# Will this change to a Trainium2 kernel pass its check?

The kernel runs 3 model parts in a row (internlm, longf, tinymoe) on the 8 cores of one Trainium2 chip. It is written with Tile and Bass and kept as a source tree under src/, which a build step joins into one file. The check builds it, runs it in the instruction-level simulator with the race detector on, and compares the outputs with a reference. The source before the change passes.

## The change

~~~diff
--- a/src/common/memory.py
+++ b/src/common/memory.py
@@ -3,6 +3,8 @@
 WEIGHTS2 = CONSTANTS_END
 X_OWN = WEIGHTS2 + 23_040
 Y_ALL = X_OWN + 2560
+FIRST = Y_ALL + 8192
+OWN_ROWS = FIRST + 4096
 BIASES = Y_ALL + 5 * 4096
 WORK = BIASES + 1792
 WORK_END = END
--- a/src/common/stream.py
+++ b/src/common/stream.py
@@ -8,7 +8,7 @@
     src: Any
     queue: str = "sync"
 class Stream:
-    def __init__(self, tc, marks, ring=12, soft=3):
+    def __init__(self, tc, marks, ring=12, soft=6):
         self.tc, self.nc, self.marks, self.count = tc, tc.nc, marks, 0
         self.hard = cycle([tc.alloc_semaphore(f"stream_{n}") for n in range(ring)])
         self.soft = cycle([tc.alloc_semaphore(f"soft_{n}") for n in range(soft)])
--- a/src/internlm/attention.py
+++ b/src/internlm/attention.py
@@ -4,6 +4,7 @@
 from src.common.types import BF16, F32, P
 from src.internlm.config import HEAD, QUERIES, SCALE, TILES
 BANK_TILES = 4
+LATER = (0, TILES - 1)
 def score(k, plan, i, g):
     ring = k.pairs if i < BANK_TILES else k.wide
     out = ring.take("score", [P, i + 1, P], F32)
@@ -13,30 +14,32 @@
         k.nc.tensor.matmul(out[:, first:last, :], lhsT=query, rhs=keys[:, first:last, :], start=True, stop=last <= i)
     chain(k.nc, out[:, i, :], [(k.consts.ident[:], k.consts.upto[:])], start=False)
     return out
+def score_heads(k, plan, i):
+    plan.scores[i] = [score(k, plan, i, g)[:].rearrange("t j r -> t (j r)") for g in range(QUERIES)]
 def begin_weights(k, plan, i):
-    scores = [score(k, plan, i, g)[:].rearrange("t j r -> t (j r)") for g in range(QUERIES)]
     tiles = plan.weighted[i] = [plan.weights.take() for _ in range(QUERIES)]
     flat = [t[:].rearrange("t j r -> t (j r)")[:, : (i + 1) * P] for t in tiles]
     plan.scored[i] = flat, plan.small.take()[:]
-    exponents(k.nc, flat, scores, SCALE, plan.scored[i][1])
+    exponents(k.nc, flat, plan.scores[i], SCALE, plan.scored[i][1])
 def end_weights(k, plan, i):
     normalize(k.nc, *plan.scored[i])
 def weigh(k, plan, i):
+    score_heads(k, plan, i)
     begin_weights(k, plan, i)
     end_weights(k, plan, i)
-def flip_weights(k, plan, i):
+def flip_weights(k, plan, i, engines=("dve", "act")):
     count = i + 1
     turned = plan.weightsT.take()
-    turns = k.pairs if count == TILES else k.turns
-    for g, engine in enumerate(("dve", "act")):
-        bank = turns.take("turn", [P, count, P], BF16)
+    for g, engine in enumerate(engines):
+        bank = (k.flips if i in LATER else k.turns).take("turn", [P, count, P], BF16)
         flip(k.nc, bank, [plan.weighted[i][g][:, j, :] for j in range(count)], k.consts.ident)
         copy(k.nc, engine, turned[:, :count, g, :], bank[:])
     plan.weighted[i] = turned
-def mix_values(k, link, plan, i):
-    out = (k.sums if i == TILES - 1 else k.mixes).take("mix", [HEAD, QUERIES, P], F32)
+def mix_values(k, plan, i):
+    out = (k.sums if i in LATER else k.mixes).take("mix", [HEAD, QUERIES, P], F32)
     chain(k.nc, out[:], [(plan.v[:, j, :], plan.weighted[i][:, j]) for j in range(i + 1)])
-    mix = plan.mix.take()
-    copy(k.nc, "act", mix[:], out[:])
-    link.gather(plan.mix_all[i][:], mix[:], "R e g t -> S e R g t")
+    plan.mixed[i] = plan.mix.take()
+    copy(k.nc, "act", plan.mixed[i][:], out[:])
+def gather_heads(link, plan, i):
+    link.gather(plan.mix_all[i][:], plan.mixed[i][:], "R e g t -> S e R g t")
 
--- a/src/internlm/loads.py
+++ b/src/internlm/loads.py
@@ -2,10 +2,10 @@
 from src.common.types import P
 from src.internlm.config import ANGLE_PARTS, CHUNKS, QUERIES, STEPS, TILES, WEIGHTS
 from src.internlm.tokens import far_columns, near_columns
-def projection_loads(k, plan, c):
+def projection_loads(k, plan, c, weights):
     size = STEPS // CHUNKS
-    for (name, _), tile in zip(WEIGHTS, plan.w[c]):
-        src = k.ins[f"internlm_{name}"][:, :].rearrange("(p s) n -> p s n", s=STEPS)
+    for w in weights:
+        tile, src = plan.w[c][w], k.ins[f"internlm_{WEIGHTS[w][0]}"][:, :].rearrange("(p s) n -> p s n", s=STEPS)
         yield Load(tile, tile[:], src[:, c * size : (c + 1) * size, :])
 def angle_loads(k, plan, part):
     rows = slice(ANGLE_PARTS[part][0] * P, (ANGLE_PARTS[part][-1] + 1) * P)
@@ -15,11 +15,13 @@
     x = [Load(plan.x[i], plan.x[i][:], k.ins["internlm_x"][i * P : (i + 1) * P, :]) for i in range(TILES)]
     yield Load(plan.gain_row, plan.gain_row[:], k.ins["internlm_g_a"][:].unsqueeze(0), "scalar")
     yield x[0]
-    yield from projection_loads(k, plan, 0)
+    yield from projection_loads(k, plan, 0, (1, 2))
     yield x[1]
+    yield from projection_loads(k, plan, 1, (1, 2))
     yield from angle_loads(k, plan, 0)
-    yield from projection_loads(k, plan, 1)
     yield x[2]
+    yield from projection_loads(k, plan, 0, (0,))
+    yield from projection_loads(k, plan, 1, (0,))
     yield from angle_loads(k, plan, 1)
     yield from x[3:]
 def output_loads(k, plan, core):
--- a/src/internlm/output.py
+++ b/src/internlm/output.py
@@ -13,7 +13,7 @@
 def own_first(plan):
     return plan.y_far[:, TILES * FAR_COLUMNS :]
 def project_near(k, link, plan, i):
-    out = project_columns(k, k.outputs, plan, i, plan.w_near, plan.x_near[:, i, :])
+    out = project_columns(k, k.outputs if i else k.lone, plan, i, plan.w_near, plan.x_near[:, i, :])
     if i == 0:
         copy(k.nc, "act", own_first(plan), out[:])
         return
@@ -21,7 +21,7 @@
     copy(k.nc, "dve", y[:], out[:])
     link.gather(plan.y_near[i][:], y[:], "R t c -> S t R c")
 def project_far(k, plan, i):
-    out = project_columns(k, k.far, plan, i, plan.w_far, plan.x_far[:, i, :])
+    out = project_columns(k, k.far if i else k.lone, plan, i, plan.w_far, plan.x_far[:, i, :])
     copy(k.nc, "act", own_far(plan, i), out[:])
 def send_far(link, plan):
     plan.landed = link.to_first([plan.far[:, :, :]], [(lambda rank: plan.far[rank, :, :], plan.y_far[:])])
--- a/src/internlm/plan.py
+++ b/src/internlm/plan.py
@@ -1,5 +1,5 @@
 from src.common.arena import A, B, C, D, Ring
-from src.common.memory import GATHERED, WORK, WORK_END, X_OWN, Y_ALL
+from src.common.memory import FIRST, GATHERED, WORK, WORK_END, X_OWN, Y_ALL
 from src.common.types import BF16, CORES, F32, P
 from src.internlm.config import ANGLE_PARTS, CHUNKS, FAR_COLUMNS, HEAD, NEAR_COLUMNS, PACK, QUERIES, STEPS, TILES, TURNED, WEIGHTS, WIDTH
 class Plan:
@@ -7,13 +7,13 @@
         a = k.arena
         tiles = range(TILES)
         self.x = [a.sbuf("x", [P, WIDTH], BF16, C + 4096 * i, "load-attn1") for i in tiles]
-        size, at, self.w = STEPS // CHUNKS, C + 20_480, []
-        for c in range(CHUNKS):
-            self.w.append([])
-            for name, width in WEIGHTS:
-                self.w[c].append(a.sbuf(name, [P, size, width], BF16, at, "load-attn1"))
-                at += size * width * 2
+        s, self.w = k.area(C + 20_480, C + 36_864), [[None] * len(WEIGHTS) for _ in range(CHUNKS)]
+        for w in (1, 2, 0):
+            for c in range(CHUNKS):
+                name, width = WEIGHTS[w]
+                self.w[c][w] = s.take(name, [P, STEPS // CHUNKS, width], BF16, "load-attn1" if w else "load-attn2")
         self.xT = Ring(a, "xT", [P, STEPS, P], BF16, D, 2, "attn1")
+        self.first_xT = a.sbuf("first_xT", [P, STEPS, P], BF16, FIRST, "attn1-attn2")
         self.mix_all = [a.sbuf("mix_all", [P, CORES, QUERIES, P], BF16, GATHERED + 4096 * i, "load-proj1") for i in tiles]
         s = k.area(D + 28_672, D + 36_864)
         self.w_near = s.take("w_near", [P, CORES, QUERIES, NEAR_COLUMNS], BF16, "load-proj1")
@@ -37,6 +37,7 @@
         ]
         self.root = s.take("root", [P, TILES], F32, "load-attn1")
         self.mean_square = s.take("mean_square", [P, TILES], F32, "load-attn1")
+        self.squares = s.take("squares", [P, 2], F32, "load-attn1")
         self.raw = s.ring("raw", [P, TURNED, HEAD], BF16, 1, "attn1")
         self.qk = s.ring("qk", [P, TURNED, HEAD], BF16, 1, "attn1")
         self.part = s.ring("part", [P, 2, TURNED, HEAD], BF16, 1, "attn1")
@@ -46,7 +47,8 @@
         self.weightsT = s.ring("weightsT", [P, TILES, QUERIES, P], BF16, 1, "attn1")
         self.small = s.ring("small", [P, 4, QUERIES], F32, 4, "attn1")
         self.mix = s.ring("mix", [P, QUERIES, P], BF16, 3, "attn1")
-        self.scaled, self.flipped, self.projected, self.heads, self.scored, self.weighted = {}, {}, {}, {}, {}, {}
+        self.scaled, self.flipped, self.projected, self.raws, self.heads = {}, {}, {}, {}, {}
+        self.scores, self.scored, self.weighted, self.mixed = {}, {}, {}, {}
     def angles_of(self, i):
         part = next(n for n, tiles in enumerate(ANGLE_PARTS) if i in tiles)
         return [t[:, i - ANGLE_PARTS[part][0], :] for t in self.angles[part]]
--- a/src/internlm/qkv.py
+++ b/src/internlm/qkv.py
@@ -1,37 +1,45 @@
 from src.common.evac import copy, scaled
 from src.common.pe import flip
 from src.common.types import ALU, BF16, F32, P
-from src.internlm.config import CHUNKS, HEAD, QKV, STEPS, TURNED
-def project(k, plan, i, steps):
-    if steps[0] == 0:
-        plan.projected[i] = k.heads.take("qkv", [P, QKV], F32)
-    out, xT, size = plan.projected[i], plan.flipped[i], STEPS // CHUNKS
-    for s in steps:
-        at = 0
-        for tile in plan.w[s // size]:
-            width = tile.shape[-1]
-            start, stop = (s, at) == (0, 0), s == STEPS - 1 and at + width == QKV
-            rhs = tile[:, s % size, :]
-            k.nc.tensor.matmul(out[:, at : at + width], lhsT=xT[:, s, :], rhs=rhs, start=start, stop=stop, skip_group_check=True)
-            at += width
-def turn_heads(k, plan, i):
-    nc = k.nc
-    root, qkv = plan.root[:, i : i + 1], plan.projected[i]
-    raw, part, qk = plan.raw.take(), plan.part.take(), plan.qk.take()
-    scaled(nc, "act", raw[:].rearrange("t h e -> t (h e)"), qkv[:, 0 : TURNED * HEAD], root)
-    scaled(nc, "act", plan.v[:, i, :], qkv[:, TURNED * HEAD :], root)
-    pairs, straight, crossed, out = (t.rearrange("t h (two e) -> t h two e", two=2) for t in (raw[:], part[:, 0], part[:, 1], qk[:]))
+from src.internlm.config import CHUNKS, HEAD, QKV, QUERIES, STEPS, TURNED, WEIGHTS
+QUERY, KEY = range(QUERIES), range(QUERIES, TURNED)
+SIZE = STEPS // CHUNKS
+def spot(weight):
+    at = sum(width for _, width in WEIGHTS[:weight])
+    return slice(at, at + WEIGHTS[weight][1])
+def open_bank(k, plan, i):
+    plan.projected[i] = k.heads.take("qkv", [P, QKV], F32)
+def project(k, plan, i, chunk, weights, start, stop):
+    out, xT = plan.projected[i], plan.flipped[i]
+    for n in range(SIZE):
+        for w in weights:
+            first, last = (n, w) == (0, weights[0]), (n, w) == (SIZE - 1, weights[-1])
+            rhs = plan.w[chunk][w][:, n, :]
+            lhsT = xT[:, chunk * SIZE + n, :]
+            k.nc.tensor.matmul(out[:, spot(w)], lhsT=lhsT, rhs=rhs, start=start and first, stop=stop and last, skip_group_check=True)
+def scale_heads(k, plan, i, heads=range(TURNED)):
+    some, root, qkv = slice(heads[0], heads[-1] + 1), plan.root[:, i : i + 1], plan.projected[i]
+    raw = plan.raws[i] = plan.raw.take()
+    wide = qkv[:, heads[0] * HEAD : (heads[-1] + 1) * HEAD]
+    scaled(k.nc, "act", raw[:, some].rearrange("t h e -> t (h e)"), wide, root)
+    if heads[-1] == KEY[0]:
+        scaled(k.nc, "act", plan.v[:, i, :], qkv[:, TURNED * HEAD :], root)
+def turn_heads(k, plan, i, heads=range(TURNED)):
+    nc, count, some = k.nc, len(heads), slice(heads[0], heads[-1] + 1)
+    raw, part, qk = plan.raws[i], plan.part.take(), plan.qk.take()
+    views = (raw[:, some], part[:, 0, some], part[:, 1, some], qk[:, some])
+    pairs, straight, crossed, out = (t.rearrange("t h (two e) -> t h two e", two=2) for t in views)
     cos, sin = plan.angles_of(i)
-    cos = cos.unsqueeze(1).unsqueeze(1).to_broadcast([P, TURNED, 2, HEAD // 2])
-    sin = sin.unsqueeze(1).to_broadcast([P, TURNED, HEAD // 2])
+    cos = cos.unsqueeze(1).unsqueeze(1).to_broadcast([P, count, 2, HEAD // 2])
+    sin = sin.unsqueeze(1).to_broadcast([P, count, HEAD // 2])
     nc.vector.tensor_tensor(straight, pairs, cos, ALU.mult)
     for half in range(2):
         nc.vector.tensor_tensor(crossed[:, :, half, :], pairs[:, :, 1 - half, :], sin, ALU.mult)
     for half, op in enumerate((ALU.subtract, ALU.add)):
         nc.vector.tensor_tensor(out[:, :, half, :], straight[:, :, half, :], crossed[:, :, half, :], op)
     plan.heads[i] = qk
-def flip_heads(k, plan, i):
-    bank = k.flips.take("flip", [P, TURNED, P], BF16)
-    flip(k.nc, bank, [plan.heads[i][:, h, :] for h in range(TURNED)], k.consts.ident)
-    copy(k.nc, "dve", plan.qkT[:, i], bank[:])
+def flip_heads(k, plan, i, heads=range(TURNED)):
+    bank = k.flips.take("flip", [P, len(heads), P], BF16)
+    flip(k.nc, bank, [plan.heads[i][:, h, :] for h in heads], k.consts.ident)
+    copy(k.nc, "dve", plan.qkT[:, i, heads[0] : heads[-1] + 1], bank[:])
 
--- a/src/internlm/tokens.py
+++ b/src/internlm/tokens.py
@@ -18,14 +18,21 @@
 def scale_tokens(k, plan, i):
     plan.scaled[i] = plan.xg.take()
     k.nc.vector.tensor_tensor(plan.scaled[i][:], plan.x[i][:], plan.gain[:], ALU.mult)
+def square_half(k, plan, i, half):
+    columns = slice(half * WIDTH // 2, (half + 1) * WIDTH // 2)
+    mean_square(k.nc, plan.squares[:, half : half + 1], plan.x[i][:, columns], WIDTH, plan.junk.take()[:, columns])
+def add_squares(k, plan, i, core):
+    k.nc.gpsimd.tensor_tensor(plan.mean_square[:, i : i + 1], plan.squares[:, 0:1], plan.squares[:, 1:2], ALU.add)
+    roots(k, plan, i, core)
 def statistics(k, plan, i, core):
-    one = slice(i, i + 1)
-    mean_square(k.nc, plan.mean_square[:, one], plan.x[i][:], WIDTH, plan.junk.take()[:])
-    inverse_root(k.nc, plan.root[:, one], plan.mean_square[:, one], EPS, k.consts.half[:])
+    mean_square(k.nc, plan.mean_square[:, i : i + 1], plan.x[i][:], WIDTH, plan.junk.take()[:])
+    roots(k, plan, i, core)
+def roots(k, plan, i, core):
+    inverse_root(k.nc, plan.root[:, i : i + 1], plan.mean_square[:, i : i + 1], EPS, k.consts.half[:])
     k.nc.gpsimd.tensor_copy(plan.x_near[:, i, :], plan.x[i][:, near_columns(core)])
     k.nc.gpsimd.tensor_copy(plan.x_far[:, i, :], plan.x[i][:, far_columns(core)])
 def flip_tokens(k, plan, i):
-    xT = plan.flipped[i] = plan.xT.take()
+    xT = plan.flipped[i] = plan.xT.take() if i else plan.first_xT
     blocks = plan.scaled[i][:].rearrange("t (p s) -> t s p", s=STEPS)
     for half, engine in enumerate(("dve", "act")):
         bank = k.flips.take("flip", [P, HALF, P], BF16)
--- a/src/longf/plan.py
+++ b/src/longf/plan.py
@@ -1,5 +1,5 @@
 from src.common.arena import D
-from src.common.memory import BIASES, EARLY, GATHERED, LATE, WEIGHTS2, WORK, WORK_END, X_OWN, Y_ALL
+from src.common.memory import BIASES, EARLY, GATHERED, LATE, OWN_ROWS, WEIGHTS2, WORK, WORK_END, X_OWN
 from src.common.types import BF16, CORES, F32, P
 from src.longf.config import HALF, HEADS, HIDDEN_STEPS, NEAR, NEAR_OWN, NEAR_TILES, OWN, QKV, ROWS, STEPS, TILES, TOKENS, WIDTH
 class Plan:
@@ -26,11 +26,11 @@
         s = k.area(WORK, WORK_END - 1760)
         self.mix = s.take("mix2", [P, TOKENS], BF16, "attn2-ffn2")
         self.mix_all = s.take("mix2_all", [P, CORES, OWN], BF16, "attn2-ffn2")
-        self.near_wide = s.ring("near_wide", [NEAR, WIDTH], BF16, 1, "crit2")
         self.scored, self.weighted, self.flipped = {}, {}, {}
     def _near(self, k):
         s = k.area(LATE, LATE + 24_576)
         self.xT = s.ring("x2T", [P, STEPS, P], BF16, 2, "attn2-crit2")
+        self.near_wide = s.ring("near_wide", [NEAR, WIDTH], BF16, 1, "crit2")
         self.near_mix = s.take("near_mix", [P, NEAR], BF16, "attn2-crit2")
         self.near_mix_all = s.take("near_mix_all", [P, CORES, NEAR], BF16, "attn2-crit2")
         self.near_mask = s.take("near_mask", [NEAR, NEAR_TILES * P], BF16, "attn2-crit2")
@@ -44,10 +44,10 @@
         s = k.area(D + 1536, D + 3520)
         self.norms = s.take("norms", [P, 2, HALF], BF16, "attn2-ffn2")
         self.params = s.take("params", [P, 2 * STEPS + 1, 8], F32, "attn2-ffn2")
-        s = k.area(WORK_END - 1760, WORK_END)
+        s = k.area(WORK_END - 1760, WORK_END - 160)
         self.scratch = s.ring("scratch2", [P, 24], F32, 2, "crit2-ffn2")
     def _own(self, k):
-        s = k.area(X_OWN, Y_ALL)
+        s = k.area(OWN_ROWS, OWN_ROWS + 2048)
         self.total = s.take("total2", [P, STEPS, OWN], BF16, "ffn2")
         self.midT = s.take("mid2T", [P, STEPS, OWN], BF16, "ffn2")
         s = k.area(WEIGHTS2, WEIGHTS2 + 4608)
--- a/src/schedule.py
+++ b/src/schedule.py
@@ -9,7 +9,6 @@
 from src.internlm import output as output1
 from src.internlm import qkv as qkv1
 from src.internlm import tokens as tokens1
-from src.internlm.config import STEPS as STEPS1
 from src.internlm.config import TILES as TILES1
 from src.internlm.plan import Plan as Plan1
 from src.longf import attention as attention2
@@ -25,8 +24,7 @@
 from src.tinymoe import tokens as tokens3
 from src.tinymoe.pipeline import Pipeline
 from src.tinymoe.plan import Plan as Plan3
-QUARTER = STEPS1 // 4
-LATER_SENDS = 13
+LATER_SENDS = 14
 class Schedule:
     def __init__(self, k):
         self.k = k
@@ -46,23 +44,43 @@
     def begin(self):
         self.load(loads1.first_loads(self.k, self.one))
         self.core, self.pool_core = self.k.nc.sync.partition_id(), self.k.nc.gpsimd.partition_id()
-        self.connect([t[:] for t in self.one.mix_all[:-1] + [self.one.y_near[i] for i in (1, 2, 3)]], 2 * TILES1 - 3, spare=LATER_SENDS)
+        self.connect([t[:] for t in self.one.mix_all[1:-1] + [self.one.y_near[i] for i in (1, 2, 3)]], 2 * TILES1 - 4, spare=LATER_SENDS)
     def internlm(self):
         k, p = self.k, self.one
+        def kv(i, c):
+            if c == 0:
+                qkv1.open_bank(k, p, i)
+            qkv1.project(k, p, i, c, (1, 2), c == 0, (i, c) == (0, 1))
+        def q(i, c):
+            if (i, c) == (0, 0):
+                qkv1.open_bank(k, p, i)
+            qkv1.project(k, p, i, c, (0,), (i, c) == (0, 0), c == 1)
         return {
             "load_w_o": lambda: self.load(loads1.output_loads(k, p, self.pool_core)),
             "stats": lambda i: tokens1.statistics(k, p, i, self.pool_core),
+            "square": lambda i, half: tokens1.square_half(k, p, i, half),
+            "add_squares": lambda i: tokens1.add_squares(k, p, i, self.pool_core),
             "flip": lambda i: tokens1.flip_tokens(k, p, i),
             "spread_gain": lambda: tokens1.spread_gain(k, p),
             "scale": lambda i: tokens1.scale_tokens(k, p, i),
-            "project": lambda i, q: qkv1.project(k, p, i, range(q * QUARTER, (q + 1) * QUARTER)),
+            "kv": kv,
+            "q": q,
+            "raise_heads": lambda i: qkv1.scale_heads(k, p, i),
+            "raise_key": lambda: qkv1.scale_heads(k, p, 0, qkv1.KEY),
+            "raise_query": lambda: qkv1.scale_heads(k, p, 0, qkv1.QUERY),
             "turn": lambda i: qkv1.turn_heads(k, p, i),
+            "turn_key": lambda: qkv1.turn_heads(k, p, 0, qkv1.KEY),
+            "turn_query": lambda: qkv1.turn_heads(k, p, 0, qkv1.QUERY),
+            "flip_key": lambda: qkv1.flip_heads(k, p, 0, qkv1.KEY),
+            "flip_query": lambda: qkv1.flip_heads(k, p, 0, qkv1.QUERY),
             "flip_heads": lambda i: qkv1.flip_heads(k, p, i),
             "weigh": lambda i: attention1.weigh(k, p, i),
             "begin_weights": lambda i: attention1.begin_weights(k, p, i),
             "end_weights": lambda i: attention1.end_weights(k, p, i),
-            "flip_weights": lambda i: attention1.flip_weights(k, p, i),
-            "mix": lambda i: attention1.mix_values(k, self.link, p, i),
+            "flip_weights": lambda i, *engines: attention1.flip_weights(k, p, i, engines or ("dve", "act")),
+            "score": lambda i: attention1.score_heads(k, p, i),
+            "mix": lambda i: (attention1.mix_values(k, p, i), i and attention1.gather_heads(self.link, p, i)),
+            "send_first": lambda: attention1.gather_heads(self.link, p, 0),
             "near_out": lambda i: output1.project_near(k, self.link, p, i),
             "far_out": lambda i: output1.project_far(k, p, i),
             "send_far": lambda: output1.send_far(self.link, p),
@@ -72,8 +90,8 @@
     def longf(self):
         k, p = self.k, self.two
         def near_links():
-            arrivals = (p.near_mix_all, p.near_parts, p.near_out_rows, self.one.mix_all[-1], self.one.y_near[4])
-            self.connect([t[:] for t in arrivals], 5, "near")
+            arrivals = (p.near_mix_all, p.near_parts, p.near_out_rows, self.one.mix_all[-1], self.one.y_near[4], self.one.mix_all[0])
+            self.connect([t[:] for t in arrivals], 6, "near")
         def last_links():
             arrivals = (p.mix_all, p.midT_all, *p.parts, self.three.parts, self.three.y_all)
             self.connect([*(t[:] for t in arrivals), self.one.far[:, :, :]], 8, "last")
--- a/src/score.py
+++ b/src/score.py
@@ -10,8 +10,20 @@
 spread_gain = step("spread_gain")
 scale = step("scale")
 load_w_o = step("load_w_o")
-project = step("project")
+kv = step("kv")
+q = step("q")
+raise_heads = step("raise_heads")
+raise_key = step("raise_key")
+raise_query = step("raise_query")
 turn = step("turn")
+turn_key = step("turn_key")
+turn_query = step("turn_query")
+flip_key = step("flip_key")
+flip_query = step("flip_query")
+score = step("score")
+square = step("square")
+add_squares = step("add_squares")
+send_first = step("send_first")
 flip_heads = step("flip_heads")
 weigh = step("weigh")
 flip_weights = step("flip_weights")
@@ -63,14 +75,13 @@
 load_lower = step("load_lower")
 INTERNLM = (
     spread_gain(), wake(20), scale(0), flip(0), stats(0), load_biases(), load_rows(),
-    project(0, 0), project(0, 1), scale(1), flip(1), stats(1), scale(2), project(0, 2), project(0, 3), turn(0), load_w_o(), stats(2),
-    load_heads(), project(1, 0), project(1, 1), flip(2), project(1, 2), scale(3), flip_heads(0), weigh(0), project(1, 3),
-    turn(1), stats(3),
-    project(2, 0), project(2, 1), flip_heads(1), flip_weights(0), flip(3), weigh(1), mix(0), project(2, 2), scale(4),
-    project(2, 3), turn(2), stats(4), late_consts(),
-    project(3, 0), flip_heads(2), flip_weights(1), project(3, 1), mix(1), weigh(2), flip(4), project(3, 2), project(3, 3),
-    turn(3), flip_weights(2), project(4, 0), flip_heads(3), mix(2), weigh(3), project(4, 1), project(4, 2), project(4, 3),
-    flip_weights(3), turn(4), mix(3), near_out(1), flip_heads(4), begin_weights(4), near_out(2), end_weights(4), near_out(3),
+    kv(0, 0), scale(1), flip(1), stats(1), kv(0, 1), raise_key(), turn_key(), scale(2), load_w_o(), load_heads(),
+    kv(1, 0), kv(1, 1), flip_key(), flip(2), stats(2), q(1, 0), q(1, 1), scale(3), raise_heads(1), turn(1), kv(2, 0),
+    flip(3), stats(3), kv(2, 1), flip_heads(1), q(2, 0), score(1), begin_weights(1), q(2, 1), raise_heads(2), end_weights(1), turn(2),
+    kv(3, 0), late_consts(), kv(3, 1), flip_weights(1), scale(4), q(3, 0), flip_heads(2), mix(1), q(3, 1), raise_heads(3),
+    score(2), begin_weights(2), turn(3), square(4, 0), flip(4), flip_heads(3), end_weights(2), score(3), flip_weights(2, "act", "act"),
+    begin_weights(3), kv(4, 0), mix(2), kv(4, 1), end_weights(3), flip_weights(3), square(4, 1), add_squares(4), q(4, 0), mix(3), q(4, 1),
+    raise_heads(4), turn(4), near_out(1), flip_heads(4), score(4), begin_weights(4), near_out(2), end_weights(4), near_out(3),
 )
 CROSSING = (
     links(0), near_consts(), flip2(0), project2(0), flip2(1), flip_heads2(0), project2(1), flip2(2), mark(1),
@@ -78,19 +89,19 @@
 )
 LONGF = (
     near_attend(0), mix(4), near_attend(1), near(0), warm(2), near_attend(2), near_attend(3),
-    flip_rows(), weigh2(0), mark(2), load_small(), load_lift(0, 1, after=2), load_lift(1, after=2), near_out(4),
+    flip_rows(), weigh2(0), mark(2), load_small(), load_lift(0, 1, after=2), load_lift(1, after=2), q(0, 0), q(0, 1), raise_query(), turn_query(),
+    near_out(4),
     near(1), far_out(3), near(2), far_out(2), near(3), near(4), near(5), near(6), mark_sent(4), load_lower(0, after=4),
-    weigh2(1), merge_gains(), far_out(4),
-    near(7), far_out(0), near(8), mark_sent(3), flip2(3), project2(3), load_lift(2, after=3), flip_heads2(3), near_out(0),
-    load_own(),
+    flip_query(), score(0), merge_gains(), begin_weights(0), far_out(4), end_weights(0), flip_weights(0), mix(0),
+    near(7), near(8), send_first(), mark_sent(3), flip2(3), project2(3), load_lift(2, after=3), flip_heads2(3), weigh2(1), load_own(),
 )
 TINYMOE = (
     flip3(), keep3(), far_out(1), links(1), weigh2(2), lift(0, 0), flip_weights2(0), lift(0, 1), mix2(0), flip_weights2(1), weigh2(3),
     lift(0, 2), mix2(1), flip_weights2(2), lift(0, 3), mix2(2), flip_weights2(3), lift(1, 0), mix2(3), own(0), load_lower(1), load_lift(3),
-    load_lower(2), scales(), send_far(), lift(1, 1), lift(1, 2), factors(), gate(0), lift(1, 3), gate(1),
+    load_lower(2), scales(), lift(1, 1), lift(1, 2), factors(), gate(0), lift(1, 3), gate(1),
     spread_norm(0), spread_norm(1), lower(0), lift(2, 0), lift(2, 1), own(1), lift(2, 2), lift(2, 3), own(2), mark_sent(6),
-    load_lower(3, after=6), load_lift(4), load_lower(4), gate(2), lower(1), expert(3), own_lift(0), own_lift(1), own_lift(2),
-    lower(3), own_lower(0), own_lower(1), own_lower(2), own(3), own_lower(3), own_lower(4), own_lower(5), own(4),
+    load_lower(3, after=6), load_lift(4), load_lower(4), gate(2), lower(1), expert(3), far_out(0), near_out(0), send_far(), own_lift(0), own_lift(1),
+    own_lift(2), lower(3), own_lower(0), own_lower(1), own_lower(2), own(3), own_lower(3), own_lower(4), own_lower(5), own(4),
     store_near(1, 2, 3, 4), store_far(), lift(4), gate(4), own(5), lower(4), finish(0), own(6), own(7), finish(1), finish(2),
 )
 
--- a/src/tinymoe/plan.py
+++ b/src/tinymoe/plan.py
@@ -33,10 +33,11 @@
         self.yT = d.take("yT", [P, source, TOKENS], BF16, "moe-moe2")
         self.squares = d.take("squares", [P, source, TOKENS], BF16, "moe")
         self.hidden = k.area(D, D + 1536).ring("hidden3", [P, HIDDEN_STEPS, TOKENS], BF16, 2, "moe-moe2")
+        s = k.area(WORK_END - 160, WORK_END)
         self.gain_raw = s.take("gain3", [P, STEPS // 2, 2], BF16, "attn2-moe2")
         self.merged = s.take("merged", [P, 2, STEPS], F32, "attn2-moe2")
         self.gates = s.take("gates", [TOKENS, EXPERTS], BF16, "attn2-moe2")
-        s = k.area(GATHERED, GATHERED + 10_240)
+        s = k.area(GATHERED + 4096, GATHERED + 12_288)
         self.parts = s.take("parts3", [TOKENS, CORES, COLUMNS], BF16, "ffn2-out")
         self.y_all = s.take("y3_all", [TOKENS, CORES, COLUMNS], BF16, "ffn2-out")
         self.total = s.take("total3", [TOKENS, COLUMNS], BF16, "ffn2-out")
~~~

## Review

This read asks how the arena in src/common/arena.py ties a tensor's address to a lifetime name.

~~~text
$ cat -n src/common/arena.py | sed -n '1,64p'
1	from math import prod
2	from src.common.types import BYTES
3	SLOT = 36_864
4	A, B, C, D = (n * SLOT for n in range(4))
5	SMALL = 4 * SLOT
6	END = 212_800
7	BANK = 2048
8	PHASES = ("load", "attn1", "proj1", "attn2", "crit2", "ffn2", "moe", "moe2", "out")
9	def size_of(shape, dtype):
10	    return -(-prod(shape[1:]) * BYTES[dtype] // 32) * 32
11	class Arena:
12	    def __init__(self, tc, stack):
13	        self.pool = stack.enter_context(tc.sbuf_pool(name="arena", bufs=1))
14	        self.banks = stack.enter_context(tc.psum_pool(name="banks", bufs=1))
15	        self.spots = []
16	        self.count = 0
17	    def fresh(self, name):
18	        self.count += 1
19	        return f"{name}_{self.count}"
20	    def claim(self, name, at, size, life):
21	        first, last = (PHASES.index(x) for x in (life.split("-") * 2)[:2])
22	        assert at % 32 == 0 and at + size <= END, (name, at, size)
23	        for other, lo, hi, since, until in self.spots:
24	            clash = at < hi and lo < at + size and first <= until and since <= last
25	            assert not clash, f"{name} and {other} share bytes"
26	        self.spots.append((name, at, at + size, first, last))
27	    def put(self, name, shape, dtype, at):
28	        label = self.fresh(name)
29	        return self.pool.tile(list(shape), dtype, name=label, tag=label, offset=at)
30	    def sbuf(self, name, shape, dtype, at, life):
31	        self.claim(name, at, size_of(shape, dtype), life)
32	        return self.put(name, shape, dtype, at)
33	    def psum(self, name, shape, dtype, bank):
34	        assert bank + -(-prod(shape[1:]) * BYTES[dtype] // BANK) <= 8, name
35	        label = self.fresh(name)
36	        return self.banks.tile(list(shape), dtype, name=label, tag=label, offset=bank * BANK)
37	class Area:
38	    def __init__(self, arena, start, end):
39	        self.arena, self.at, self.end = arena, start, end
40	    def _room(self, name, shape, dtype, count=1):
41	        at = self.at
42	        self.at += size_of(shape, dtype) * count
43	        assert self.at <= self.end, f"{name} ends at {self.at}, past {self.end}"
44	        return at
45	    def take(self, name, shape, dtype, life):
46	        return self.arena.sbuf(name, shape, dtype, self._room(name, shape, dtype), life)
47	    def ring(self, name, shape, dtype, count, life):
48	        return Ring(self.arena, name, shape, dtype, self._room(name, shape, dtype, count), count, life)
49	class Banks:
50	    def __init__(self, arena, banks, width=1):
51	        self.arena, self.places, self.turn = arena, banks[::width], 0
52	    def take(self, name, shape, dtype):
53	        bank = self.places[self.turn % len(self.places)]
54	        self.turn += 1
55	        return self.arena.psum(name, shape, dtype, bank)
56	class Ring:
57	    def __init__(self, arena, name, shape, dtype, at, count, life):
58	        self.arena, self.name, self.shape, self.dtype, self.at, self.count, self.turn = arena, name, list(shape), dtype, at, count, 0
59	        self.size = size_of(shape, dtype)
60	        arena.claim(name, at, self.size * count, life)
61	    def take(self):
62	        at = self.at + self.size * (self.turn % self.count)
63	        self.turn += 1
64	        return self.arena.put(self.name, self.shape, self.dtype, at)
~~~

The schedule decides which links a step uses. This read asks how connect, spare and the phases are laid out in src/schedule.py before the change.

~~~text
$ cat -n src/schedule.py | sed -n '1,80p'
1	from contextlib import ExitStack
2	from src import score
3	from src.common.exchange import exchange
4	from src.common.pe import keep_warm
5	from src.common.program import Program
6	from src.common.types import ENGINE, F32, P
7	from src.internlm import attention as attention1
8	from src.internlm import loads as loads1
9	from src.internlm import output as output1
10	from src.internlm import qkv as qkv1
11	from src.internlm import tokens as tokens1
12	from src.internlm.config import STEPS as STEPS1
13	from src.internlm.config import TILES as TILES1
14	from src.internlm.plan import Plan as Plan1
15	from src.longf import attention as attention2
16	from src.longf import loads as loads2
17	from src.longf import near, own
18	from src.longf import params as params2
19	from src.longf import qkv as qkv2
20	from src.longf import tokens as tokens2
21	from src.longf.plan import Plan as Plan2
22	from src.tinymoe import experts as experts3
23	from src.tinymoe import loads as loads3
24	from src.tinymoe import output as output3
25	from src.tinymoe import tokens as tokens3
26	from src.tinymoe.pipeline import Pipeline
27	from src.tinymoe.plan import Plan as Plan3
28	QUARTER = STEPS1 // 4
29	LATER_SENDS = 13
30	class Schedule:
31	    def __init__(self, k):
32	        self.k = k
33	        self.one, self.two, self.three = Plan1(k), Plan2(k), Plan3(k)
34	        self.links = ExitStack()
35	        self.link = self.mark = None
36	        self.steps = self.internlm() | self.longf() | self.tinymoe()
37	    def connect(self, outs, sends, stream=None, spare=0):
38	        self.links.close()
39	        self.link = self.links.enter_context(exchange(self.k.tc, outs, sends, stream, spare))
40	    def play(self, steps):
41	        for step in steps:
42	            self.mark = step.after
43	            self.steps[step.name](*step.numbers)
44	    def load(self, loads):
45	        self.k.stream.load(loads, self.mark)
46	    def begin(self):
47	        self.load(loads1.first_loads(self.k, self.one))
48	        self.core, self.pool_core = self.k.nc.sync.partition_id(), self.k.nc.gpsimd.partition_id()
49	        self.connect([t[:] for t in self.one.mix_all[:-1] + [self.one.y_near[i] for i in (1, 2, 3)]], 2 * TILES1 - 3, spare=LATER_SENDS)
50	    def internlm(self):
51	        k, p = self.k, self.one
52	        return {
53	            "load_w_o": lambda: self.load(loads1.output_loads(k, p, self.pool_core)),
54	            "stats": lambda i: tokens1.statistics(k, p, i, self.pool_core),
55	            "flip": lambda i: tokens1.flip_tokens(k, p, i),
56	            "spread_gain": lambda: tokens1.spread_gain(k, p),
57	            "scale": lambda i: tokens1.scale_tokens(k, p, i),
58	            "project": lambda i, q: qkv1.project(k, p, i, range(q * QUARTER, (q + 1) * QUARTER)),
59	            "turn": lambda i: qkv1.turn_heads(k, p, i),
60	            "flip_heads": lambda i: qkv1.flip_heads(k, p, i),
61	            "weigh": lambda i: attention1.weigh(k, p, i),
62	            "begin_weights": lambda i: attention1.begin_weights(k, p, i),
63	            "end_weights": lambda i: attention1.end_weights(k, p, i),
64	            "flip_weights": lambda i: attention1.flip_weights(k, p, i),
65	            "mix": lambda i: attention1.mix_values(k, self.link, p, i),
66	            "near_out": lambda i: output1.project_near(k, self.link, p, i),
67	            "far_out": lambda i: output1.project_far(k, p, i),
68	            "send_far": lambda: output1.send_far(self.link, p),
69	            "store_near": lambda *tiles: output1.store_near(k, p, tiles),
70	            "store_far": lambda: output1.store_far(k, self.link, p),
71	        }
72	    def longf(self):
73	        k, p = self.k, self.two
74	        def near_links():
75	            arrivals = (p.near_mix_all, p.near_parts, p.near_out_rows, self.one.mix_all[-1], self.one.y_near[4])
76	            self.connect([t[:] for t in arrivals], 5, "near")
77	        def last_links():
78	            arrivals = (p.mix_all, p.midT_all, *p.parts, self.three.parts, self.three.y_all)
79	            self.connect([*(t[:] for t in arrivals), self.one.far[:, :, :]], 8, "last")
80	        group = attention2.near_group()
~~~

Arena.claim refuses overlapping bytes whose phases meet, and connect closes the previous exchange before it opens one. This read asks which arrivals and emission order the rest of src/schedule.py sets.

~~~text
$ cat -n src/schedule.py | sed -n '80,159p'
80	        group = attention2.near_group()
81	        tile = attention2.tile_group
82	        near_steps = (
83	            lambda: near.begin_projection(k, p, self.one),
84	            lambda: near.end_projection(k, p),
85	            lambda: near.norm_mid(k, p),
86	            lambda: near.flip_mid(k, p),
87	            lambda: near.lift(k, p),
88	            lambda: near.begin_lower(k, p),
89	            lambda: near.lower(k, self.link, p),
90	            lambda: near.sum_parts(k, p),
91	            lambda: near.norm_sums(k, self.link, p),
92	        )
93	        near_attention = (
94	            lambda: attention2.score_heads(k, p, group),
95	            lambda: attention2.soften(k, p, group),
96	            lambda: attention2.flip_weights(k, p, group),
97	            lambda: (attention2.mix_values(k, p, group, p.near_mix[:]), attention2.gather_near(self.link, p)),
98	        )
99	        own_steps = (
100	            lambda: attention2.scatter_own(self.link, p),
101	            lambda: own.project(k, p),
102	            lambda: own.gather_mid(k, self.link, p),
103	            lambda: own.scatter_parts(self.link, p, 0),
104	            lambda: own.scatter_parts(self.link, p, 1),
105	            lambda: own.add(k, p),
106	            lambda: own.finish(k, p),
107	            lambda: own.send(self.link, p),
108	        )
109	        return {
110	            "mark": lambda n: k.marks.pass_by(k.nc.tensor, n),
111	            "mark_sent": lambda n: k.marks.pass_by(k.nc.gpsimd, n),
112	            "hold_sends": lambda n: k.marks.hold_sends(n),
113	            "late_consts": lambda: k.consts.late(),
114	            "wake": lambda n: keep_warm(k.nc, k.flips.take("warm", [P, P], F32)[:], k.consts.ident[:], n),
115	            "warm": lambda n, bank=0: keep_warm(k.nc, k.arena.psum("warm", [P, 512], F32, bank)[:], p.w_o[:, 0, 0:512], 2 * n),
116	            "near_consts": lambda: near.constants(k, p),
117	            "flip_rows": lambda: params2.flip_rows(k, p),
118	            "spread_norm": lambda n: own.spread_norm(k, p, n),
119	            "flip2": lambda j: tokens2.flip_tokens(k, p, self.one, j),
120	            "project2": lambda j: qkv2.project(k, p, j),
121	            "flip_heads2": lambda j: qkv2.flip_heads(k, p, j),
122	            "links": lambda n: (near_links, last_links)[n](),
123	            "load_heads": lambda: self.load(loads2.head_loads(k, p, self.pool_core)),
124	            "load_biases": lambda: self.load(loads2.bias_loads(k, p, self.core)),
125	            "load_rows": lambda: self.load(loads2.row_loads(k, p)),
126	            "load_own": lambda: loads2.load_own_rows(k, p, self.one),
127	            "weigh2": lambda j: attention2.weigh(k, p, tile(j)),
128	            "flip_weights2": lambda j: attention2.flip_weights(k, p, tile(j)),
129	            "mix2": lambda j: attention2.mix_values(k, p, tile(j), p.mix[:, j * 128 : (j + 1) * 128]),
130	            "near_attend": lambda n: near_attention[n](),
131	            "near": lambda n: near_steps[n](),
132	            "own": lambda n: own_steps[n](),
133	            "own_lift": lambda f: own.lift(k, p, f),
134	            "own_lower": lambda s: own.lower(k, p, s),
135	        }
136	    def tinymoe(self):
137	        k, p = self.k, self.three
138	        sums, hidden = {}, {}
139	        def lift(x, *quarters):
140	            for quarter in quarters or range(4):
141	                experts3.lift(k, p, x, quarter, sums.setdefault(x, []))
142	        def gate(x):
143	            hidden[x] = experts3.gate(k, p, x, sums[x])
144	        pipeline = Pipeline(k.tc)
145	        def step(x):
146	            hidden[x] = pipeline.step(k, p, x, hidden[x - 1], self.sums)
147	        def lower(x):
148	            if x == 0:
149	                self.sums = experts3.output_banks(k)
150	            experts3.lower(k, p, x, hidden[x], self.sums)
151	        last_steps = (
152	            lambda: (output3.partial(k, p, self.sums), output3.scatter(self.link, p)),
153	            lambda: output3.finish(k, self.link, p),
154	            lambda: self.link.collect(
155	                [self.two.landed, p.landed],
156	                lambda: (own.store_output(k, self.two), output3.store(k, p)),
157	                ENGINE.SP,
158	                ENGINE.Activation,
159	            ),
~~~

The exchange object holds the semaphores of every gather, and the change moves mix_all[0] to another exchange and raises spare. This read asks who increments and waits in src/common/exchange.py.

~~~text
$ cat -n src/common/exchange.py | sed -n '1,25p'
1	from contextlib import contextmanager
2	from src.common import first
3	from src.common.types import CHIP
4	class Exchange:
5	    def __init__(self, tc, handle, spare):
6	        self.tc, self.handle, self.used = tc, handle, spare
7	    def _send(self, out, src, **pattern):
8	        sem = self.handle.sems[self.used]
9	        self.used += 1
10	        got = self.handle.remote_dma_broadcast_einops(out, src, remote_sem=sem, **pattern)
11	        self.handle.wait_inc(sem, got, acquire=[out])
12	    def to_first(self, wholes, pairs):
13	        sem = self.handle.sems[self.used]
14	        self.used += 1
15	        return sem, first.send(self.tc, self.handle, sem, pairs), wholes
16	    def collect(self, received, store, *queues):
17	        first.collect(self.tc, self.handle, received, store, *queues)
18	    def gather(self, out, src, pattern, **sizes):
19	        self._send(out, src, repeat=pattern, sizes=sizes)
20	    def scatter(self, out, src, pattern, **sizes):
21	        self._send(out, src, rearrange=pattern, sizes=sizes)
22	@contextmanager
23	def exchange(tc, outs, sends, stream=None, spare=0):
24	    with tc.collective(replica_groups=CHIP, shared_outs=outs, sems=sends + spare, stream=stream) as handle:
25	        yield Exchange(tc, handle, spare)
~~~

The lives and offsets of the longf tensors decide which bytes they share. This read asks what src/longf/plan.py places where, and in which phases.

~~~text
$ cat -n src/longf/plan.py | sed -n '1,64p'
1	from src.common.arena import D
2	from src.common.memory import BIASES, EARLY, GATHERED, LATE, WEIGHTS2, WORK, WORK_END, X_OWN, Y_ALL
3	from src.common.types import BF16, CORES, F32, P
4	from src.longf.config import HALF, HEADS, HIDDEN_STEPS, NEAR, NEAR_OWN, NEAR_TILES, OWN, QKV, ROWS, STEPS, TILES, TOKENS, WIDTH
5	class Plan:
6	    def __init__(self, k):
7	        a = k.arena
8	        s = k.area(WEIGHTS2, X_OWN)
9	        self.w_qkv = s.take("w2_qkv", [P, STEPS, QKV], BF16, "load-attn2")
10	        self.w_o = s.take("w2_o", [P, STEPS, WIDTH], BF16, "load-ffn2")
11	        self.w_up = s.take("w2_up", [P, STEPS, HIDDEN_STEPS * P], BF16, "load-ffn2")
12	        self.w_down = s.take("w2_down", [P, HIDDEN_STEPS, WIDTH], BF16, "load-ffn2")
13	        s = k.area(BIASES, WORK)
14	        self.rows = s.take("rows", [ROWS, WIDTH], BF16, "load-ffn2")
15	        self.b_up = s.take("b_up", [HIDDEN_STEPS, P], BF16, "load-ffn2")
16	        self._attention(k)
17	        self._near(k)
18	        self._own(k)
19	    def _attention(self, k):
20	        s = k.area(EARLY, LATE)
21	        self.weights = s.ring("weights2", [P, 3, P], BF16, 4, "attn2-crit2")
22	        self.weightsT = s.ring("weights2T", [P, 3, P], BF16, 4, "attn2-crit2")
23	        self.small = s.ring("small2", [P, 4, HEADS], F32, 4, "attn2-crit2")
24	        self.qkv = s.take("qkv2", [P, TILES, QKV], BF16, "attn2-crit2")
25	        self.qkT = s.take("qk2T", [P, 2, TOKENS], BF16, "attn2-crit2")
26	        s = k.area(WORK, WORK_END - 1760)
27	        self.mix = s.take("mix2", [P, TOKENS], BF16, "attn2-ffn2")
28	        self.mix_all = s.take("mix2_all", [P, CORES, OWN], BF16, "attn2-ffn2")
29	        self.near_wide = s.ring("near_wide", [NEAR, WIDTH], BF16, 1, "crit2")
30	        self.scored, self.weighted, self.flipped = {}, {}, {}
31	    def _near(self, k):
32	        s = k.area(LATE, LATE + 24_576)
33	        self.xT = s.ring("x2T", [P, STEPS, P], BF16, 2, "attn2-crit2")
34	        self.near_mix = s.take("near_mix", [P, NEAR], BF16, "attn2-crit2")
35	        self.near_mix_all = s.take("near_mix_all", [P, CORES, NEAR], BF16, "attn2-crit2")
36	        self.near_mask = s.take("near_mask", [NEAR, NEAR_TILES * P], BF16, "attn2-crit2")
37	        self.picks = [s.take("pick", [P, NEAR], BF16, "attn2-crit2") for _ in range(2)]
38	        self.near_hidden = s.take("near_hidden", [P, HIDDEN_STEPS, NEAR], BF16, "crit2")
39	        self.near_midT = s.take("near_midT", [P, STEPS, NEAR], BF16, "crit2")
40	        self.near_parts = s.take("near_parts", [NEAR, WIDTH], BF16, "attn2-crit2")
41	        self.near_rows = s.take("near_rows", [NEAR_OWN, WIDTH], BF16, "crit2")
42	        self.near_out_rows = s.take("near_out_rows", [NEAR, WIDTH], BF16, "attn2-crit2")
43	        self.near_owners = s.take("near_owners", [NEAR, NEAR_OWN], BF16, "attn2-crit2")
44	        s = k.area(D + 1536, D + 3520)
45	        self.norms = s.take("norms", [P, 2, HALF], BF16, "attn2-ffn2")
46	        self.params = s.take("params", [P, 2 * STEPS + 1, 8], F32, "attn2-ffn2")
47	        s = k.area(WORK_END - 1760, WORK_END)
48	        self.scratch = s.ring("scratch2", [P, 24], F32, 2, "crit2-ffn2")
49	    def _own(self, k):
50	        s = k.area(X_OWN, Y_ALL)
51	        self.total = s.take("total2", [P, STEPS, OWN], BF16, "ffn2")
52	        self.midT = s.take("mid2T", [P, STEPS, OWN], BF16, "ffn2")
53	        s = k.area(WEIGHTS2, WEIGHTS2 + 4608)
54	        self.hidden = s.take("hidden2", [P, HIDDEN_STEPS, TOKENS], BF16, "ffn2-out")
55	        self.wide = s.take("wide2", [P, HALF], BF16, "ffn2-out")
56	        self.y = s.take("y2", [P, HALF], BF16, "ffn2-out")
57	        s = k.area(WEIGHTS2 + 4608, WEIGHTS2 + 13_824)
58	        self.part = [s.take("part2", [P, CORES, STEPS // 2, OWN], BF16, "moe") for _ in range(2)]
59	        s = k.area(GATHERED + 12_288, GATHERED + 20_480)
60	        self.midT_all = s.take("mid2T_all", [P, CORES, STEPS, OWN], BF16, "attn2-ffn2")
61	        self.x_own = s.take("x2_own", [P, HALF], BF16, "attn2-ffn2")
62	        self.eighth = s.take("b_down_eighth", [P, STEPS], F32, "attn2-ffn2")
63	        s = k.area(D + 28_672, D + 36_864)
64	        self.parts = [s.take("parts2", [P, CORES, STEPS // 2 * OWN], BF16, "attn2-ffn2") for _ in range(2)]
~~~

Open hazard: near_out(0) reads w_near after links(1) while parts2 shares D+28672. How does a collective treat shared_outs?

~~~text
$ grep -rnE shared_outs lib/concourse
(library or docs, not printed)
~~~

The grep pointed into lib/concourse/tile.py at lines 2329 to 2528, where collective handles shared_outs. The w_near question stays open: how do docs/ describe tiles placed at explicit offsets that overlap, and when the earlier tile counts as released?

~~~text
$ grep -rnE 'offset=|overlap|same bytes|released when|last use' docs
(library or docs, not printed)
~~~

Line 48 of docs/trainium-docs/programming-models/02-tile.md says Tile adds waits between overlapping tiles, tied to their first writes. Tile.py 2413 onward, within the lines the shared_outs grep pointed to, is next: does the barrier itself count as that first write of shared_outs?

~~~text
$ cat -n lib/concourse/tile.py | sed -n '2413,2492p'
(library or docs, not printed)
~~~

Tile.py lines 2482 to 2487 pass the shared APs to the ready signal as release, except on HBM pairs, so those lines did not say whether that is a write. This grep asks how lib/ defines release and acquire for dependency tracking.

~~~text
$ grep -rnE 'release: |`release|``release|release=.*(write|wait|order)|acquire.*release|released? AP' lib/concourse
(library or docs, not printed)
~~~

The grep pointed to lib/concourse/tile.py near lines 1224 to 1269, where release names buffers a peer will write, after this core's accesses. This read asks what the signal must follow on this core.

~~~text
$ cat -n lib/concourse/tile.py | sed -n '1222,1245p'
(library or docs, not printed)
~~~

Tile.py lines 1231 to 1234 say of remote_sem_update that its signal follows what this core has so far read from or written to the buffers in release; where a send was given its local_sem, the signal follows the issue of that send, not its reads. Whether near_out(0) may be moved ahead of the barrier depends on the scheduling mode. This read asks how run in src/schedule.py plays the phases, and which scheduling mode it sets.

~~~text
$ cat -n src/schedule.py | sed -n '151,182p'
151	        last_steps = (
152	            lambda: (output3.partial(k, p, self.sums), output3.scatter(self.link, p)),
153	            lambda: output3.finish(k, self.link, p),
154	            lambda: self.link.collect(
155	                [self.two.landed, p.landed],
156	                lambda: (own.store_output(k, self.two), output3.store(k, p)),
157	                ENGINE.SP,
158	                ENGINE.Activation,
159	            ),
160	        )
161	        return {
162	            "load_small": lambda: self.load(loads3.small_loads(k, p)),
163	            "load_lift": lambda x, *which: self.load(loads3.lift_loads(k, p, x, which or (0, 1))),
164	            "load_lower": lambda x: self.load(loads3.lower_loads(k, p, x)),
165	            "merge_gains": lambda: tokens3.merge_gains(k, p, self.two),
166	            "flip3": lambda: tokens3.flip_tokens(k, p, self.two),
167	            "keep3": lambda: tokens3.keep_tokens(k, p, self.two),
168	            "scales": lambda: tokens3.scales(k, p),
169	            "factors": lambda: tokens3.factors(k, p),
170	            "lift": lift,
171	            "gate": gate,
172	            "lower": lower,
173	            "expert": step,
174	            "finish": lambda n: last_steps[n](),
175	        }
176	def run(tc, ins, outs, stack):
177	    with tc.manual_schedule():
178	        s = Schedule(Program(tc, ins, outs, stack))
179	        s.begin()
180	        for steps in (score.INTERNLM, score.CROSSING, score.LONGF, score.TINYMOE):
181	            s.play(steps)
182	        s.links.close()
~~~

Manual_schedule holds. If the barrier of links(1) awaits near_out(0), the steps between them decide whether a cycle follows. This read asks which PE work src/longf/own.py puts behind arrivals of the last exchange.

~~~text
$ cat -n src/longf/own.py | sed -n '1,69p'
1	from src.common.evac import copy
2	from src.common.norms import add_parts, scale_and_shift, standardize_pairs
3	from src.common.pe import chain, cut, flip
4	from src.common.types import ALU, BF16, CORES, F32, FN, P
5	from src.longf.config import EPS, HALF, HIDDEN_STEPS, NORMS, OWN, ROW_DOWN, ROW_NORMS, ROW_O, ROWS, STEPS, TOKENS, WORKERS
6	from src.longf.params import norm_of, up_bias
7	BLOCKS = HALF // P
8	LAST = ("g_m", "b_m")
9	def project(k, plan):
10	    out = k.lone.take("out2", [P, HALF], F32)
11	    k.nc.tensor.matmul(out[:], lhsT=k.consts.ident[:], rhs=plan.x_own[:], start=True, stop=False, skip_group_check=True)
12	    pairs = [(k.consts.row(ROW_O, ROWS, OWN), plan.rows[:]), *((plan.mix_all[:, r, :], plan.w_o[:, r, :]) for r in range(WORKERS))]
13	    for n, (lhsT, w) in enumerate(pairs):
14	        for h in range(2):
15	            columns, last = w[:, h * HALF : (h + 1) * HALF], n == len(pairs) - 1
16	            k.nc.tensor.matmul(out[h * OWN : (h + 1) * OWN, :], lhsT=lhsT, rhs=columns, start=False, stop=last, skip_group_check=True)
17	    standardize_pairs(k.nc, plan.wide[:], out[:], EPS, plan.scratch.take(), k.consts.half[:])
18	def gather_mid(k, link, plan):
19	    bank = k.lone.take("flip", [P, BLOCKS, P], BF16)
20	    flip(k.nc, bank, cut(plan.wide[:]), k.consts.ident)
21	    for s in range(STEPS):
22	        h, b = divmod(s, BLOCKS)
23	        gain, bias = norm_of(plan, "a", s)
24	        scale_and_shift(k.nc, ("dve", "act")[h], plan.midT[:, s, :], bank[:, b, h * OWN : (h + 1) * OWN], gain, bias)
25	    link.gather(plan.midT_all[:], plan.midT[:], "R p s t -> S p R s t")
26	    k.nc.vector.tensor_single_scalar(plan.eighth[:], plan.params[:, 0:STEPS, ROW_DOWN], 1.0 / CORES, ALU.mult)
27	def spread_norm(k, plan, n):
28	    out = k.sums.take("spread", [P, HALF], F32)
29	    for h in range(2):
30	        row = k.consts.row(ROW_NORMS + NORMS.index(LAST[n]), ROWS, OWN)
31	        chain(k.nc, out[h * OWN : (h + 1) * OWN, :], [(row, plan.rows[:, h * HALF : (h + 1) * HALF])])
32	    copy(k.nc, "act", plan.norms[:, n, :], out[:])
33	def lift(k, plan, f):
34	    bank = k.own.take("hidden2", [P, TOKENS], F32)
35	    chain(k.nc, bank[:], [(plan.w_up[:, s, f * P : (f + 1) * P], plan.midT_all[:, :, s, :]) for s in range(STEPS)])
36	    k.nc.scalar.activation(plan.hidden[:, f, :], bank[:], FN.Gelu_apprx_tanh, bias=up_bias(plan, f))
37	def lower(k, plan, s):
38	    bank = k.own.take("down2", [P, TOKENS], F32)
39	    chain(k.nc, bank[:], [(plan.w_down[:, f, s * P : (s + 1) * P], plan.hidden[:, f, :]) for f in range(HIDDEN_STEPS)])
40	    sums, bias = bank[:].rearrange("p (r t) -> p r t", t=OWN), plan.eighth[:, s : s + 1]
41	    part = plan.part[s // BLOCKS][:, :, s % BLOCKS, :]
42	    if s % 2:
43	        k.nc.scalar.activation(part, sums, FN.Identity, bias=bias)
44	    else:
45	        k.nc.vector.tensor_scalar_add(part, sums, bias)
46	def scatter_parts(link, plan, h):
47	    link.scatter(plan.parts[h][:], plan.part[h][:].rearrange("p r s t -> p r (s t)"), "R p S c -> S p R c")
48	def add(k, plan):
49	    for h in range(2):
50	        out = plan.total[:, h * BLOCKS : (h + 1) * BLOCKS, :].rearrange("p s t -> p (s t)")
51	        add_parts(k.nc, out, plan.parts[h][:])
52	def finish(k, plan):
53	    bank = k.lone.take("rows", [P, BLOCKS, P], F32)
54	    for s in range(STEPS):
55	        h, b = divmod(s, BLOCKS)
56	        pairs = [(t[:, s, :], k.consts.ident[:]) for t in (plan.midT, plan.total)]
57	        chain(k.nc, bank[h * OWN : (h + 1) * OWN, b, :], pairs)
58	    standardize_pairs(k.nc, plan.wide[:], bank[:].rearrange("p b c -> p (b c)"), EPS, plan.scratch.take(), k.consts.half[:])
59	    for out, op, n in ((plan.wide, ALU.mult, 0), (plan.y, ALU.add, 1)):
60	        k.nc.vector.tensor_tensor(out[:], plan.wide[:], plan.norms[:, n, :], op)
61	def send(link, plan):
62	    y = plan.y[:].rearrange("p (s t) -> p s t", s=STEPS)
63	    plan.landed = link.to_first([plan.midT_all[:]], [(lambda rank: plan.midT_all[:, rank], y)])
64	def store_output(k, plan):
65	    rows = k.outs[1][:, :].rearrange("(r t) (h c) -> h t r c", t=OWN, h=2)
66	    for h, queue in enumerate((k.nc.scalar, k.nc.sync)):
67	        half = slice(h * OWN, (h + 1) * OWN)
68	        queue.dma_start(out=rows[h][:, 0, :], in_=plan.y[half, :])
69	        queue.dma_start(out=rows[h][:, 1:, :], in_=plan.midT_all[half, 1:].rearrange("p r s t -> p r (s t)"))
~~~

own(1) on PE reads mix2_all before near_out(0). How release enters the signal's operands stays unseen; tile.py lines 1231 to 1234 and line 48 of the Tile page carry the case. The check is to show whether the links(1) signal and near_out(0) wait on each other.

## Verdict

1. The change moves far_out(0) and near_out(0) from before links(1) to after expert(3). src/internlm/output.py lines 16 and 24, in the diff, show them reading w_near and w_far.
2. src/internlm/plan.py lines 18 and 19, in the diff, place w_near at D+28672. src/longf/plan.py lines 63 and 64 place the parts2 tiles from D+28672. The phase labels stay apart, so Arena.claim accepts them (src/common/arena.py lines 8 and 23 to 25).
3. links(1) lists p.parts among its arrivals (src/schedule.py line 78). The ready signal releases them (tile.py line 2487) and likely follows what this core has so far read from or written to them, as tile.py lines 1231 to 1234 say of remote_sem_update (where a send was given its local_sem, only the issue of that send counts); for tiles placed with offset=, the first write of one is held until the last use of those written before on the same bytes (Tile page line 48). Before, the uses of w_near preceded links(1). Now the signal likely waits for near_out(0).
4. run uses manual_schedule. On PE, own(1) stands ahead of near_out(0) and reads mix2_all (own.py line 12), an arrival of links(1) that is filled only after that barrier. Signal, own(1), near_out(0), signal is a cycle.
5. Closed: spare plus sends stays the same, with 6 + 8 later sends (src/schedule.py line 49 and the diff; exchange.py lines 6 to 9 and 24).
6. Open: PSUM order, the soft semaphores, and how release enters dependencies; were it no write, a race on parts2 could remain. The cycle weighs most.

Forecast: deadlock.

## The check

~~~text
tile_stack_internlm_longf_tinymoe.py: 40 modules, 1543 lines
E   concourse.bass_interp.DeadlockException: Deadlock detected!
E   Tile parts2_77_187 (needed by I-1872, InstRemoteDMABroadcastHostgenTriggerAnt from src/common/exchange.py:24) is waiting for a slot of tag 'parts2_77' (without tag= or offset=, a tile's tag is its name) of pool 'arena' (bufs=1); live tiles on the bytes of that tag's free slots: w_near_24_134.
E   Tile parts2_78_188 (needed by I-1872, InstRemoteDMABroadcastHostgenTriggerAnt from src/common/exchange.py:24) is waiting for a slot of tag 'parts2_78' (without tag= or offset=, a tile's tag is its name) of pool 'arena' (bufs=1); live tiles on the bytes of that tag's free slots: w_far_25_135.
E   Tile down_90_200 (needed by I-3784, InstRemoteWaitInc from src/common/stream.py:19) is waiting for a slot of tag 'down_90' (without tag= or offset=, a tile's tag is its name) of pool 'arena' (bufs=1); live tiles on the bytes of that tag's free slots: down_81_191.
E   If tiles on the same bytes must be live at the same time, give one of them other bytes, for example with offset= or a larger ring window.
Core 0 deadlocked waiting for tile slot parts2_77_187 (space=SB, bytes=393216, tag=Some("parts2_77_arena_97")) in I-1872
Core 0 deadlocked waiting for tile slot parts2_78_188 (space=SB, bytes=393216, tag=Some("parts2_78_arena_97")) in I-1872
Core 0 deadlocked waiting for tile slot down_90_200 (space=SB, bytes=1572864, tag=Some("down_90_arena_97")) in I-3784
(cores stuck: [0]; every core's waits and its program are in check.log)
1 failed
~~~

## Finding the cause

The output names parts2_77 and parts2_78 waiting at the links(1) signal for w_near and w_far; down_90 waits on down_81. src/ now holds the change. This read asks what src/longf/plan.py leaves free around OWN_ROWS for 6144 bytes.

~~~text
$ cat -n src/longf/plan.py | sed -n '44,64p'
44	        s = k.area(D + 1536, D + 3520)
45	        self.norms = s.take("norms", [P, 2, HALF], BF16, "attn2-ffn2")
46	        self.params = s.take("params", [P, 2 * STEPS + 1, 8], F32, "attn2-ffn2")
47	        s = k.area(WORK_END - 1760, WORK_END - 160)
48	        self.scratch = s.ring("scratch2", [P, 24], F32, 2, "crit2-ffn2")
49	    def _own(self, k):
50	        s = k.area(OWN_ROWS, OWN_ROWS + 2048)
51	        self.total = s.take("total2", [P, STEPS, OWN], BF16, "ffn2")
52	        self.midT = s.take("mid2T", [P, STEPS, OWN], BF16, "ffn2")
53	        s = k.area(WEIGHTS2, WEIGHTS2 + 4608)
54	        self.hidden = s.take("hidden2", [P, HIDDEN_STEPS, TOKENS], BF16, "ffn2-out")
55	        self.wide = s.take("wide2", [P, HALF], BF16, "ffn2-out")
56	        self.y = s.take("y2", [P, HALF], BF16, "ffn2-out")
57	        s = k.area(WEIGHTS2 + 4608, WEIGHTS2 + 13_824)
58	        self.part = [s.take("part2", [P, CORES, STEPS // 2, OWN], BF16, "moe") for _ in range(2)]
59	        s = k.area(GATHERED + 12_288, GATHERED + 20_480)
60	        self.midT_all = s.take("mid2T_all", [P, CORES, STEPS, OWN], BF16, "attn2-ffn2")
61	        self.x_own = s.take("x2_own", [P, HALF], BF16, "attn2-ffn2")
62	        self.eighth = s.take("b_down_eighth", [P, STEPS], F32, "attn2-ffn2")
63	        s = k.area(D + 28_672, D + 36_864)
64	        self.parts = [s.take("parts2", [P, CORES, STEPS // 2 * OWN], BF16, "attn2-ffn2") for _ in range(2)]
~~~

OWN_ROWS holds two tiles of 768 bytes, and D+28672 still carries parts2. This grep asks for every line of src/ that places memory from Y_ALL, FIRST, OWN_ROWS, BIASES or X_OWN, or that handles the parts tiles.

~~~text
$ grep -rnE 'Y_ALL|FIRST\b|OWN_ROWS|BIASES|X_OWN|28_672|\.parts\b' src
src/tinymoe/output.py:9:    link.scatter(plan.parts[:], plan.part[:], "R t (S c) -> S t R c")
src/tinymoe/output.py:11:    add_parts(k.nc, plan.total[:], plan.parts[:])
src/tinymoe/plan.py:41:        self.parts = s.take("parts3", [TOKENS, CORES, COLUMNS], BF16, "ffn2-out")
src/schedule.py:96:            arrivals = (p.mix_all, p.midT_all, *p.parts, self.three.parts, self.three.y_all)
src/internlm/plan.py:2:from src.common.memory import FIRST, GATHERED, WORK, WORK_END, X_OWN, Y_ALL
src/internlm/plan.py:16:        self.first_xT = a.sbuf("first_xT", [P, STEPS, P], BF16, FIRST, "attn1-attn2")
src/internlm/plan.py:18:        s = k.area(D + 28_672, D + 36_864)
src/internlm/plan.py:22:        s = k.area(X_OWN, Y_ALL)
src/internlm/plan.py:26:            i: a.sbuf("y_near", [P, CORES, NEAR_COLUMNS], BF16, Y_ALL + 1536 * (i - 1), "load-attn2") for i in tiles if i
src/internlm/plan.py:28:        self.y_far = a.sbuf("y_far", [P, PACK], BF16, Y_ALL + 6144, "load-attn2")
src/internlm/plan.py:31:        self.xg = Ring(a, "xg", [P, WIDTH], BF16, A + 28_672, 2, "load-attn1")
src/common/memory.py:4:X_OWN = WEIGHTS2 + 23_040
src/common/memory.py:5:Y_ALL = X_OWN + 2560
src/common/memory.py:6:FIRST = Y_ALL + 8192
src/common/memory.py:7:OWN_ROWS = FIRST + 4096
src/common/memory.py:8:BIASES = Y_ALL + 5 * 4096
src/common/memory.py:9:WORK = BIASES + 1792
src/longf/plan.py:2:from src.common.memory import BIASES, EARLY, GATHERED, LATE, OWN_ROWS, WEIGHTS2, WORK, WORK_END, X_OWN
src/longf/plan.py:8:        s = k.area(WEIGHTS2, X_OWN)
src/longf/plan.py:13:        s = k.area(BIASES, WORK)
src/longf/plan.py:50:        s = k.area(OWN_ROWS, OWN_ROWS + 2048)
src/longf/plan.py:63:        s = k.area(D + 28_672, D + 36_864)
src/longf/plan.py:64:        self.parts = [s.take("parts2", [P, CORES, STEPS // 2 * OWN], BF16, "attn2-ffn2") for _ in range(2)]
src/longf/own.py:47:    link.scatter(plan.parts[h][:], plan.part[h][:].rearrange("p r s t -> p r (s t)"), "R p S c -> S p R c")
src/longf/own.py:51:        add_parts(k.nc, out, plan.parts[h][:])
~~~

The grep shows y_near, y_far, first_xT and the area at OWN_ROWS, which holds total2 and mid2T in the listing before it, between Y_ALL and BIASES, so OWN_ROWS + 2048 to BIASES holds none. This read asks which PSUM banks the experts' sums hold while far_out(0) and near_out(0) use bank 0.

~~~text
$ cat -n src/tinymoe/experts.py | sed -n '1,42p'
1	from src.common.pe import chain
2	from src.common.types import ALU, F32, FN, P
3	from src.tinymoe.config import BANK_COLUMNS, EXPERTS, HIDDEN_STEPS, SOURCE_WIDTH, TOKENS, WIDTH
4	from src.tinymoe.tokens import ORDER
5	def lift_banks(k, count=2):
6	    return [k.lifts.take("lift", [P, HIDDEN_STEPS, TOKENS], F32) for _ in range(count)]
7	def lift_matrix(k, plan, w, bank, steps):
8	    for f in steps:
9	        last = chain(k.nc, bank[:, f, :], [(w[:, s, f * P : (f + 1) * P], plan.hT[:, s, :]) for s in ORDER])
10	    return last
11	def lift(k, plan, x, quarter, sums):
12	    which, half = divmod(quarter, 2)
13	    if half == 0:
14	        sums += lift_banks(k, 1)
15	    lift_matrix(k, plan, (plan.gate, plan.up)[which][x], sums[which], (2 * half, 2 * half + 1))
16	def gate(k, plan, x, sums):
17	    nc = k.nc
18	    gated, lifted, hidden = plan.gated.take(), plan.lifted.take(), plan.hidden.take()
19	    wide = [P, HIDDEN_STEPS, TOKENS]
20	    nc.vector.tensor_tensor(gated[:], sums[0][:], plan.root[:].unsqueeze(1).to_broadcast(wide), ALU.mult)
21	    nc.scalar.activation(gated[:], gated[:], FN.Silu)
22	    nc.vector.tensor_tensor(lifted[:], sums[1][:], plan.factor[:, x, :].unsqueeze(1).to_broadcast(wide), ALU.mult)
23	    nc.vector.tensor_tensor(hidden[:], gated[:], lifted[:], ALU.mult)
24	    return hidden
25	def lower(k, plan, x, hidden, sums):
26	    if x == EXPERTS - 1:
27	        for c, bank in enumerate(sums):
28	            residual(k, plan, c, bank)
29	    for c, bank in enumerate(sums):
30	        for f in range(HIDDEN_STEPS):
31	            columns = plan.down[x][:, f, c * BANK_COLUMNS : (c + 1) * BANK_COLUMNS]
32	            first, last = (x, f) == (0, 0), (x, f) == (EXPERTS - 1, HIDDEN_STEPS - 1)
33	            end = k.nc.tensor.matmul(bank[:], lhsT=hidden[:, f, :], rhs=columns, start=first, stop=last, skip_group_check=True)
34	    return end
35	def residual(k, plan, c, bank):
36	    for at in range(0, BANK_COLUMNS, 2 * P):
37	        s = (c * BANK_COLUMNS + at) // (2 * P) % (SOURCE_WIDTH // (2 * P))
38	        for b in range(2):
39	            out = bank[:, at + b : at + 2 * P : 2]
40	            k.nc.tensor.matmul(out, lhsT=plan.yT[:, 2 * s + b, :], rhs=k.consts.eighth[:], start=False, stop=False, skip_group_check=True)
41	def output_banks(k):
42	    return [k.arena.psum("down3", [TOKENS, BANK_COLUMNS], F32, bank) for bank in (1, 6, 7)][: WIDTH // BANK_COLUMNS]
~~~

Bank usage apart, down_90 waits at an InstRemoteWaitInc from stream.py line 19 for down_81. This read asks how src/common/order.py counts marks and holds loads, in case that wait outlives the parts2 cycle.

~~~text
$ cat -n src/common/order.py | sed -n '1,11p'
1	class Marks:
2	    def __init__(self, tc):
3	        self.tc, self.sems = tc, {}
4	    def pass_by(self, engine, n):
5	        self.sems[n] = self.tc.alloc_semaphore(f"mark_{n}")
6	        engine.nop().then_inc(self.sems[n], 1)
7	    def hold(self, queue, n):
8	        queue.wait_ge(self.sems[n], 1)
9	    def hold_sends(self, n):
10	        with self.tc.tile_critical(name=f"hold_{n}", done={}):
11	            self.hold(self.tc.nc.gpsimd, n)
~~~

The change keeps the mark_sent steps and load_own in their order, but moves weigh2(1) from before mark_sent(3) to just before load_own. This read asks how src/longf/loads.py orders load_own_rows.

~~~text
$ cat -n src/longf/loads.py | sed -n '1,33p'
1	import concourse.bass as bass
2	from src.common.first import arms
3	from src.common.stream import Load
4	from src.common.types import ENGINE, P
5	from src.longf.config import HALF, HEAD, HEADS, NORMS, OWN, ROW_DOWN, ROW_NORMS, ROW_O, ROW_QKV, WORKERS
6	from src.longf.tokens import rows_of
7	HEAD_COLUMNS = HEADS * HEAD
8	def by_step(src):
9	    return src.rearrange("(s p) n -> p s n", p=P)
10	def head_loads(k, plan, core):
11	    mine = bass.ds((core % WORKERS) * HEAD_COLUMNS, HEAD_COLUMNS)
12	    for n, name in enumerate("qkv"):
13	        columns = slice(n * HEAD_COLUMNS, (n + 1) * HEAD_COLUMNS)
14	        yield Load(plan.w_qkv, plan.w_qkv[:, :, columns], by_step(k.ins[f"longf_w_{name}"][:, mine]), "gpsimd")
15	def bias_loads(k, plan, core):
16	    k.nc.gpsimd.memset(plan.rows[ROW_QKV : ROW_QKV + 1, 3 * HEAD_COLUMNS :], 0.0)
17	    mine = bass.ds((core % WORKERS) * HEAD_COLUMNS, HEAD_COLUMNS)
18	    for n, name in enumerate("qkv"):
19	        columns = slice(n * HEAD_COLUMNS, (n + 1) * HEAD_COLUMNS)
20	        yield Load(plan.rows, plan.rows[ROW_QKV : ROW_QKV + 1, columns], k.ins[f"longf_b_{name}"][mine].unsqueeze(0))
21	    for row, name in ((ROW_O, "b_o"), (ROW_DOWN, "b_down"), *((ROW_NORMS + n, name) for n, name in enumerate(NORMS))):
22	        yield Load(plan.rows, plan.rows[row : row + 1, :], k.ins[f"longf_{name}"][:].unsqueeze(0))
23	    yield Load(plan.b_up, plan.b_up[:], k.ins["longf_b_up"][:].rearrange("(s p) -> s p", p=P))
24	def row_loads(k, plan):
25	    for name in ("w_o", "w_up", "w_down"):
26	        tile = getattr(plan, name)
27	        yield Load(tile, tile[:], by_step(k.ins[f"longf_{name}"][:, :]))
28	def load_own_rows(k, plan, before):
29	    for rank, _ in arms(k.tc, ENGINE.SP):
30	        tile, first = divmod(rank * OWN, P)
31	        rows = rows_of(before, tile)[first : first + OWN, :]
32	        for h in range(2):
33	            k.nc.sync.dma_start(out=plan.x_own[h * OWN : (h + 1) * OWN, :], in_=rows[:, h * HALF : (h + 1) * HALF])
~~~

Banks 1, 6 and 7 hold the sums of lower, so bank 0 is apart from them; src/common/order.py holds each mark at count 1. This patch moves parts2 off w_near and w_far. Does the kernel then build, run and match?

The message names parts2_77 and parts2_78, needed by the ready signal of the exchange opened at src/common/exchange.py line 24, and the live w_near_24 and w_far_25 on their bytes. src/longf/plan.py line 63 and src/internlm/plan.py line 18 both place them from D+28672. The change in src/score.py moved far_out(0) and near_out(0) from before links(1) to after expert(3), so both weights stay live when links(1) releases parts2. On PE, own(1) precedes those two and needs mix2_all, which arrives only after that signal, so the waits close a circle. down_90 waiting for down_81 is likely a result. The two parts take 6144 bytes, exactly what lies free from OWN_ROWS + 2048 = Y_ALL + 14336 to BIASES = Y_ALL + 20480.

~~~diff
--- a/src/longf/plan.py
+++ b/src/longf/plan.py
@@ -60,6 +60,6 @@
         self.midT_all = s.take("mid2T_all", [P, CORES, STEPS, OWN], BF16, "attn2-ffn2")
         self.x_own = s.take("x2_own", [P, HALF], BF16, "attn2-ffn2")
         self.eighth = s.take("b_down_eighth", [P, STEPS], F32, "attn2-ffn2")
-        s = k.area(D + 28_672, D + 36_864)
+        s = k.area(OWN_ROWS + 2048, BIASES)
         self.parts = [s.take("parts2", [P, CORES, STEPS // 2 * OWN], BF16, "attn2-ffn2") for _ in range(2)]
 
~~~

The build will likely find no cycle, since the links(1) signal no longer needs the bytes of w_near and w_far, and the late far_out(0) and near_out(0) likely read intact weights. The check likely passes; a further fault in the change stays possible.

~~~text
tile_stack_internlm_longf_tinymoe.py: 40 modules, 1543 lines
Relative error of output 0 in the simulator: 3.709e-03
Relative error of output 1 in the simulator: 7.009e-03
Relative error of output 2 in the simulator: 7.950e-03
1 passed
~~~

## Why

The changed src/score.py puts far_out(0) and near_out(0) after links(1), where they still read w_far and w_near. Both weights shared bytes in the area from D+28672 with the two parts2 tiles, which links(1) lists among its arrivals. The build stopped with a deadlock: the instruction from src/common/exchange.py line 24 waited for the parts2 slots, with w_near and w_far live on their bytes. Moving parts2 alone to OWN_ROWS + 2048 gave a pass. The runs do not isolate the rest of the circle; it likely runs through own(1), which precedes those late steps and reads mix2_all, an arrival of the same exchange. In this kernel, opening links(1) failed while parts2 lay on weights with reads still to come, and held where those reads preceded links(1) or parts2 lay on other bytes.

Read before the verdict: src/common/arena.py:1-64, src/schedule.py:1-80, src/schedule.py:80-159, src/common/exchange.py:1-25, src/longf/plan.py:1-64, lib/concourse/tile.py:2413-2492, lib/concourse/tile.py:1222-1245, src/schedule.py:151-182, src/longf/own.py:1-69.
